# Will this change to a Trainium2 kernel pass its check?

The kernel runs 3 model parts in a row (eva02, sana, gemma270) on the 8 cores of one Trainium2 chip. It is written with Tile and Bass and kept as a source tree under src/, which a build step joins into one file. The check builds it, runs it in the instruction-level simulator with the race detector on, and compares the outputs with a reference. The source before the change passes.

## The change

~~~diff
--- a/src/common/turn.py
+++ b/src/common/turn.py
@@ -28,16 +28,22 @@
     mark = lane.mark(inst)
     m.bank_free(mark, bank)
     return mark
-def normalized(m, moments, x, x_at, z, out, pieces, scale, bias, again=()):
-    marks, done = {}, []
+def normal_blocks(m, moments, x, x_at, z, pieces):
+    ready, turned = [], []
     for ks, _, _ in pieces:
         a, b = ks[0] * 128, ks[-1] * 128 + 128
-        done.append(moments.rows(z[:, a:b], x[:, a:b], *(mark for at, mark in x_at if at < b)))
-    for (ks, bank, lane), ready in zip(pieces, done):
-        turned = blocks(m, bank, [z[:, k * 128 : (k + 1) * 128] for k in ks], [ready])
+        ready.append(moments.rows(z[:, a:b], x[:, a:b], *(mark for at, mark in x_at if at < b)))
+    for (ks, bank, _), mark in zip(pieces, ready):
+        turned.append(blocks(m, bank, [z[:, k * 128 : (k + 1) * 128] for k in ks], [mark]))
+    return turned
+def normal_out(m, turned, out, pieces, scale, bias, again=()):
+    marks = {}
+    for (ks, bank, lane), mark in zip(pieces, turned):
         places = [(i, k) for i, k in enumerate(ks)] + [(ks.index(b), k) for b, k in again if b in ks]
-        got = out_scaled(m, lane, bank, [(i * 128, out[:, k, :], scale(k), bias(k)) for i, k in places], turned)
+        got = out_scaled(m, lane, bank, [(i * 128, out[:, k, :], scale(k), bias(k)) for i, k in places], mark)
         marks |= {k: mark for (_, k), mark in zip(places, got)}
     in_turn = [k for together in zip_longest(*(ks for ks, _, _ in pieces)) for k in together if k is not None]
     return {k: marks[k] for k in in_turn + [k for _, k in again]}
+def normalized(m, moments, x, x_at, z, out, pieces, scale, bias, again=()):
+    return normal_out(m, normal_blocks(m, moments, x, x_at, z, pieces), out, pieces, scale, bias, again)
 
--- a/src/common/warm.py
+++ b/src/common/warm.py
@@ -4,4 +4,8 @@
     for _ in range(count):
         inst = m.nc.tensor.matmul(m.psum.bank(bank), m.const["hot"][:, 0, :], m.const["spare_row"], start=True, stop=True)
     m.bank_free(m.pe.mark(inst), bank)
+def while_coming(m, bank, mark):
+    sem, total, section = mark
+    for n in range(2, total, 2):
+        keep(m, bank, 1, (sem, n, section))
 
--- a/src/sana/layer.py
+++ b/src/sana/layer.py
@@ -12,11 +12,14 @@
     qkv.queries(m, L, cols)
     project.begin(m, L, rows, 0, 1)
     beside_state()
-def from_state(m, L, cols, rows, beside_norm):
+def from_state(m, L, rows, beside_norm):
     project.project(m, L, rows)
     back = beside_norm()
-    project.turned(m, L, cols)
-    m.stream.hold("s_down2", *L.h2T_at.values())
+    project.turn_own(m, L)
+    m.stream.hold("s_down2", L.h2T_turned[-1])
+    return back
+def sums(m, L, cols, rows, back):
+    project.share(m, L, cols)
     m.preload("Gelu_apprx_tanh")
     back()
     ffn.up(m, L, cols)
--- a/src/sana/project.py
+++ b/src/sana/project.py
@@ -32,10 +32,14 @@
         eps = m.const["eps_sana"] if c == C.CHUNKS - 1 else None
         L.x1_at.append((a, L.m2.leave(c, m.psum.bank(bank, C.CHUNK), L.x1[:, a:b], done, eps)))
         m.bank_free(L.x1_at[-1][1], bank)
-def turned(m, L, cols):
+PIECES = [((0, 1), 4), ((2, 3, 4), 6), ((5, 6, 7, 8), 5)]
+def pieces(m):
+    return [(ks, bank, lane) for (ks, bank), lane in zip(PIECES, (m.act, m.act, m.dve))]
+def turn_own(m, L):
+    L.h2T_turned = turn.normal_blocks(m, L.m2, L.x1, L.x1_at, L.z, pieces(m))
+def share(m, L, cols):
     m.act.wait(cols.ready)
     m.dve.wait(cols.ready)
-    pieces = [((0, 1), 4, m.act), ((2, 3, 4), 6, m.act), ((5, 6, 7, 8), 5, m.dve)]
-    L.h2T_at = turn.normalized(m, L.m2, L.x1, L.x1_at, L.z, L.hT, pieces, lambda k: cols.col("sana_g_m", k), lambda k: cols.col("sana_b_m", k))
+    L.h2T_at = turn.normal_out(m, L.h2T_turned, L.hT, pieces(m), lambda k: cols.col("sana_g_m", k), lambda k: cols.col("sana_b_m", k))
     L.peer_at = m.exchange.to_peer("s_hT", L.hT_peer, L.hT, list(L.h2T_at.values()))
 
--- a/src/schedule.py
+++ b/src/schedule.py
@@ -66,7 +66,7 @@
         attend.run(m, E, lambda i, bank: cache.turn_keys(m, G, (7, 8, 0, 1)[i], bank))
         m.preload("Sqrt")
         project.trade(m, E, rows)
-        warm.keep(m, 7, 5)
+        warm.while_coming(m, 7, E.recv_at)
         cols.turn(4)
         scols.turn(7)
         gcols.turn(6)
@@ -81,14 +81,15 @@
             return turn_keys([3], [7], m.act)
         there = []
         sana.to_state(m, S, scols, rows, E.y_at, beside_norm, lambda: gemma_tables.build(m, G, gcols))
-        m.stream.issue(upto="s_down1")
+        back = sana.from_state(m, S, rows, lambda: turn_keys((4, 5, 6), (7, 1, 2), m.dve, m.dve, m.dve))
+        m.stream.issue(upto="s_down3")
     with tc.manual_schedule(engines={mybir.EngineType.SP}):
         with m.section("y0_there"):
             m.exchange.await_at_first(there[0], y0_all)
         store(nc, m.pid, outs[0], y0_all, E.y)
-        with m.section("sana"):
-            sana.from_state(m, S, scols, rows, lambda: turn_keys((4, 5, 6), (7, 1, 2), m.dve, m.dve, m.dve))
-            m.stream.issue(upto="s_down3")
+        with m.section("sana_sums"):
+            sana.sums(m, S, scols, rows, back)
+            m.stream.issue(upto="g_q1k")
             load_cache(m, G, "v", [], [0])
             m.stream.issue()
         last_layer(m, S, G, outs, y1_all, rows)
~~~

## Review

The diff calls warm.while_coming with E.recv_at and splits the sana section of src/schedule.py in two around a manual section. Starting from that hunk: what surrounds it, which sections exist, and what is issued on the stream in which order?

~~~text
$ cat -n src/schedule.py | sed -n '40,119p'
40	    rows = consts.Rows(m, shelf, 2496)
41	    strided = consts.Strided(m, shelf, "eva02_g_a", "eva02_b_a")
42	    def turn_keys(groups, banks, *lanes):
43	        back = [cache.turn_keys(m, G, n, bank) for n, bank in zip(groups, banks)]
44	        return lambda: [write(lane) for write, lane in zip(back, lanes)]
45	    with m.section("eva02_sana"):
46	        consts.load(m, m.act)
47	        tokens.load_trig(m, E, m.act)
48	        tokens.load_tiles(m, E, lambda: strided.load(m.sp))
49	        m.preload("Sqrt")
50	        biases.clear()
51	        biases.load(m.sp)
52	        consts.build(m)
53	        hello = m.exchange.hello(m.const["ones_at"])
54	        eva02.begin(m, E)
55	        eva02.fill(m, E)
56	        eva02.projections(m, E, biases, strided)
57	        for x in (cols, scols, gcols, rows):
58	            x.clear()
59	        m.sp.wait(hello, m.exchange.sent["hT3"])
60	        small = [lambda: tokens.load_own(m, E), lambda: rows.load(m.sp, ROWS), lambda: cols.load(m.sp), lambda: scols.load(m.sp), lambda: gcols.load(m.sp)]
61	        for load, upto in zip(small, ("e_o0", "e_o1", "e_o2", "e_gate0", "e_up0")):
62	            m.stream.issue(upto=upto)
63	            load()
64	        load_cache(m, G, "k", [*E.z_at.values()])
65	        m.stream.issue(upto="e_up1")
66	        attend.run(m, E, lambda i, bank: cache.turn_keys(m, G, (7, 8, 0, 1)[i], bank))
67	        m.preload("Sqrt")
68	        project.trade(m, E, rows)
69	        warm.keep(m, 7, 5)
70	        cols.turn(4)
71	        scols.turn(7)
72	        gcols.turn(6)
73	        m.sp.wait(m.exchange.sent["mix"])
74	        m.stream.issue(upto="e_down3")
75	        take = lambda i, view, out, mark: norm_in.take(m, S, i, view, out, mark)
76	        at_end = lambda: sana_qkv.begin(m, rows, ("k", 0), ("k", 1))
77	        eva02.rest(m, E, cols, rows, take, lambda: turn_keys([2], [7], m.act), at_end)
78	        load_cache(m, G, "v", [E.v_done], [1])
79	        def beside_norm():
80	            there.append(m.exchange.to_first("y0", y0_all, E.y, [at for _, at in E.y_at]))
81	            return turn_keys([3], [7], m.act)
82	        there = []
83	        sana.to_state(m, S, scols, rows, E.y_at, beside_norm, lambda: gemma_tables.build(m, G, gcols))
84	        m.stream.issue(upto="s_down1")
85	    with tc.manual_schedule(engines={mybir.EngineType.SP}):
86	        with m.section("y0_there"):
87	            m.exchange.await_at_first(there[0], y0_all)
88	        store(nc, m.pid, outs[0], y0_all, E.y)
89	        with m.section("sana"):
90	            sana.from_state(m, S, scols, rows, lambda: turn_keys((4, 5, 6), (7, 1, 2), m.dve, m.dve, m.dve))
91	            m.stream.issue(upto="s_down3")
92	            load_cache(m, G, "v", [], [0])
93	            m.stream.issue()
94	        last_layer(m, S, G, outs, y1_all, rows)
95	def last_layer(m, S, G, outs, y1_all, rows):
96	    nc, wait, there = m.nc, m.exchange, []
97	    tail, cut = sana.finish(m, S, rows, G.y1_width), SANA.SPANS[2][0]
98	    with m.section("gemma270_scores"):
99	        m.preload("Sqrt")
100	        gemma.to_scores(m, G, tail, S.y_at, lambda: there.append(wait.to_first("y1", y1_all, S.y, S.y_at[0:3], slice(0, cut))))
101	    with m.section("gemma270_values"):
102	        gemma.from_scores(m, G, tail, lambda: wait.to_first("y1_last", y1_all, S.y, S.y_at[3:], slice(cut, None), there[0]))
103	    with m.section("y1_there"):
104	        wait.await_at_first(there[0], y1_all, 2)
105	    with m.section("gemma270_rest"):
106	        gemma.rest(m, G)
107	        wait.settle()
108	    for name, a, b in (("xm", 0, 80), ("parts", 80, 128)):
109	        with m.section(f"{name}_sent"):
110	            wait.pass_after(wait.sent[name], y1_all)
111	        store(nc, m.pid, outs[1], y1_all, S.y, a, b)
112	    nc.sync.dma_start(out=outs[2].rearrange("n (k d) -> (n k) d", d=128), in_=G.rows[0 : 16 * 5, :])
~~~

The diff moves from_state ahead of y0_there, which stands at src/schedule.py lines 85-88 of the listing, with y0 sent by m.exchange.to_first at line 80. From the names m.exchange and E.recv_at in that file and the diff: which semaphores, totals and waits does the exchange class set for received data, and what does await_at_first require?

~~~text
$ cat -n src/common/exchange.py | sed -n '1,80p'
1	from concourse.replica_groups import get_cc_xor_peer_info, get_hbm_peer
2	from src.common import order
3	from src.common.arena import FP32, WIDTH
4	ARMS, CORES = 128, 8
5	ENGINES = 8
6	def route_to_first(logical):
7	    peer = get_cc_xor_peer_info(logical, logical % CORES)
8	    mask, kept = peer.peer_dma_mask, 0
9	    for bit in range(16):
10	        if mask >> bit & 1 and kept.bit_count() < ENGINES:
11	            kept |= 1 << bit
12	    assert kept.bit_count() == ENGINES
13	    return peer.peer_pid, peer.peer_routing_id, kept
14	class Exchange:
15	    PAIR_ENGINES = 16
16	    def __init__(self, m):
17	        self.m = m
18	        self.at = 0
19	        self.sent = {}
20	    def box(self, name, shape, dtype):
21	        n = WIDTH[dtype]
22	        for d in shape[1:]:
23	            n *= d
24	        t = self.m.sbuf.place(name, shape, dtype, "mail", self.at)
25	        self.at += -(-n // 32) * 32
26	        return t
27	    def semaphores(self, name):
28	        return self.m.tc.alloc_semaphore(f"{name}_there"), self.m.tc.alloc_semaphore(f"{name}_here")
29	    def spread(self, name, out, in_, after, **pattern):
30	        m = self.m
31	        there, here = self.semaphores(name)
32	        m.pool.wait(*after)
33	        m.nc.gpsimd.remote_dma_broadcast_einops(out, in_, remote_sem=there, local_sem=here, **pattern)
34	        self.sent[name] = (here, m.nc.gpsimd.remote_dma_broadcast_local_sem_inc, None)
35	        return (there, 16, None)
36	    def hello(self, after):
37	        out = self.box("hello", [128, 8, 2], FP32)
38	        return self.spread("hello", out[0:16], self.m.const["zero"][0:16, 0:2], [after], repeat="R p c -> S p R c")
39	    def to_peer(self, name, out, in_, after):
40	        m, g = self.m, self.m.nc.gpsimd
41	        there, here = self.semaphores(name)
42	        m.pool.wait(*after)
43	        for arm in g.switch_core_id(n=ARMS):
44	            peer = get_hbm_peer(arm.pa)
45	            assert peer.peer_dma_mask.bit_count() == self.PAIR_ENGINES
46	            g.remote_dma(out, in_, there, here, peer.peer_pid, peer.peer_routing_id, peer.peer_dma_mask)
47	        self.sent[name] = (here, self.PAIR_ENGINES, None)
48	        return (there, self.PAIR_ENGINES, None)
49	    def to_first(self, name, whole, in_, after, cols=slice(None), there=None):
50	        m, g = self.m, self.m.nc.gpsimd
51	        there, here = there or m.tc.alloc_semaphore(f"{name}_there"), m.tc.alloc_semaphore(f"{name}_here")
52	        m.pool.wait(*after)
53	        for arm in g.switch_core_id(n=ARMS):
54	            rank = arm.logical % CORES
55	            if rank:
56	                g.remote_dma(order.blocks(whole)[rank][:, cols], in_[:, cols], there, here, *route_to_first(arm.logical))
57	            else:
58	                g.sem_inc(here, ENGINES)
59	        self.sent[name] = (here, ENGINES, None)
60	        m.named.append(whole)
61	        return there
62	    def await_at_first(self, there, whole, parts=1):
63	        m, s = self.m, self.m.nc.sync
64	        total = (CORES - 1) * ENGINES * parts
65	        s.wait_ge(there, (m.pid == 0) * total)
66	        s.clobber_nop([s.lower_ap(whole)])
67	        m.also[m.sp.mark(s.nop())] = [whole]
68	    def pass_after(self, mark, whole):
69	        m, s = self.m, self.m.nc.sync
70	        m.sp.wait(mark)
71	        s.keepalive_nop([s.lower_ap(whole)])
72	        m.also[m.sp.mark(s.nop())] = [whole]
73	    def settle(self, *arrivals):
74	        self.m.pool.wait(*self.sent.values(), *arrivals)
~~~

The result shows spread returning a mark of 16 with section None (src/common/exchange.py line 35). await_at_first waits for 56 on the first core when parts is 1, and for 0 elsewhere (lines 64-65). From project.trade and E.recv_at in src/schedule.py and the diff: is E.recv_at that mark, or one of to_peer?

~~~text
$ cat -n src/eva02/project.py | sed -n '1,50p'
1	from concourse import mybir
2	from src.common import dense, turn
3	from src.common.norm import Moments
4	from src.eva02 import config as C
5	OP = mybir.AluOpType
6	PIECES = ((0, 0, 512), (1, 512, 768), (2, 768, 1024))
7	def trade(m, L, rows):
8	    L.recv_at = m.exchange.spread("mix", L.recv, L.mixT, L.mixT_at, rearrange="R p (S t) -> S p R t")
9	    m.pe.wait(L.own_at)
10	    for bank, a, b in PIECES:
11	        dense.begin(m, bank, b - a, rows.row("eva02_b_o", a, b), (0, m.const["eye"], L.own[:, a:b]))
12	def project(m, L):
13	    marks = []
14	    for bank, a, b in PIECES:
15	        rhs = lambda k: m.stream.use(f"e_o{k // 3}")[:, k % 3, a:b]
16	        marks.append(dense.group(m, bank, b - a, lambda k: L.recv[:, k, :], rhs, range(8), None, lambda k: L.recv_at, first=False))
17	    for i in range(3):
18	        m.stream.done(f"e_o{i}", marks[-1])
19	    return marks
20	def moments(m, L, marks):
21	    L.mo, L.x1_at = Moments(m, L.ffn_shelf, "mo", len(PIECES)), []
22	    for i, (bank, a, b) in enumerate(PIECES):
23	        eps = m.const["eps"] if i == len(PIECES) - 1 else None
24	        L.x1_at.append((a, L.mo.leave(i, m.psum.bank(bank, b - a), L.x1[:, a:b], marks[i], eps)))
25	        m.bank_free(L.x1_at[-1][1], bank)
26	def turn_own(m, L, cols):
27	    m.act.wait(cols.ready)
28	    m.dve.wait(cols.ready)
29	    pieces = [((0, 1, 2), 2, m.act), ((3, 4, 5, 6, 7), 3, m.dve)]
30	    own = turn.normalized(m, L.mo, L.x1, L.x1_at, L.z, L.zT[0], pieces, lambda k: cols.col("eva02_g_m", k), lambda k: cols.col("eva02_b_m", k))
31	    L.z_read = m.pe.so_far
32	    peer = m.exchange.to_peer("zT", L.zT[1], L.zT[0], list(own.values()))
33	    L.zT_at = [own, dict.fromkeys(own, peer)]
~~~

The earlier result showed spread and to_peer both returning marks of 16 units. From warm.keep in the diff: where are the lane wait, bank_free, mark and hold defined?

~~~text
$ grep -rnE 'def (keep|wait|mark|bank_free|hold|issue|also|section|preload|load_cache|while_coming)\b|warm\.|recv_at|h2T_at|s_down|h2T' src
src/sana/mix.py:16:    warm.keep(m, 5, 3)
src/sana/mix.py:26:    warm.keep(m, 5, 4)
src/sana/layer.py:19:    m.stream.hold("s_down2", *L.h2T_at.values())
src/sana/project.py:39:    L.h2T_at = turn.normalized(m, L.m2, L.x1, L.x1_at, L.z, L.hT, pieces, lambda k: cols.col("sana_g_m", k), lambda k: cols.col("sana_b_m", k))
src/sana/project.py:40:    L.peer_at = m.exchange.to_peer("s_hT", L.hT_peer, L.hT, list(L.h2T_at.values()))
src/sana/plan.py:58:        out.append(Load(f"s_down{i}", parts))
src/sana/ffn.py:15:            ready = lambda k: L.h2T_at[k] if g == 0 else L.peer_at
src/sana/ffn.py:16:            done = dense.turned(m, bank, lambda k, t: t[:, k, :], lambda k: tokens[:, k, :], tiles, list(L.h2T_at), ready)
src/sana/ffn.py:32:    rhs = lambda k: m.stream.use_all(f"s_down{k // 3}", C.D)[rows(k), k % 3, cols]
src/sana/ffn.py:36:            m.stream.done(f"s_down{i}", mark)
src/schedule.py:69:        warm.keep(m, 7, 5)
src/schedule.py:84:        m.stream.issue(upto="s_down1")
src/schedule.py:91:            m.stream.issue(upto="s_down3")
src/common/warm.py:1:def keep(m, bank, count, *after):
src/common/stream.py:45:    def hold(self, name, *marks):
src/common/stream.py:47:    def issue(self, upto=None):
src/common/machine.py:12:    def mark(self, inst):
src/common/machine.py:19:    def wait(self, *marks):
src/common/machine.py:55:    def section(self, name):
src/common/machine.py:71:    def preload(self, function):
src/common/machine.py:75:    def bank_free(self, mark, *banks):
src/gemma270/plan.py:40:def load_cache(m, L, n, after, seqs=range(C.SEQS)):
src/eva02/layer.py:20:    warm.keep(m, 0, 7, m.const["hot_at"])
src/eva02/layer.py:25:    warm.keep(m, 0, 6)
src/eva02/layer.py:37:    warm.keep(m, 6, 6)
src/eva02/layer.py:45:    warm.keep(m, 6, 3)
src/eva02/layer.py:58:    warm.keep(m, 6, 2)
src/eva02/project.py:8:    L.recv_at = m.exchange.spread("mix", L.recv, L.mixT, L.mixT_at, rearrange="R p (S t) -> S p R t")
src/eva02/project.py:16:        marks.append(dense.group(m, bank, b - a, lambda k: L.recv[:, k, :], rhs, range(8), None, lambda k: L.recv_at, first=False))
~~~

src/eva02/project.py line 8 answers it: E.recv_at is the spread mark of 16 units, and line 16 has the projection wait for it. s_down2 is held in src/sana/layer.py line 19, and wait and mark stand in src/common/machine.py. From those lines: how does wait treat smaller counts and a section of None, and does it drop a wait already covered?

~~~text
$ cat -n src/common/machine.py | sed -n '1,80p'
1	from contextlib import contextmanager
2	from concourse import mybir
3	from src.common import arena
4	class Lane:
5	    def __init__(self, tc, engine, name):
6	        self.e = engine
7	        self.sem = tc.alloc_semaphore(f"{name}_count")
8	        self.n, self.seen, self.section = 0, {}, None
9	    def enter(self, section):
10	        self.n, self.section = 0, section
11	        self.seen = {k: v for k, v in self.seen.items() if k[1] is None}
12	    def mark(self, inst):
13	        inst.then_inc(self.sem, 1)
14	        self.n += 1
15	        return (self.sem, self.n, self.section)
16	    @property
17	    def so_far(self):
18	        return (self.sem, self.n, self.section)
19	    def wait(self, *marks):
20	        for m in marks:
21	            if isinstance(m, list):
22	                self.wait(*m)
23	            elif m is not None and m[2] in (None, self.section):
24	                sem, value, section = m
25	                key = (id(sem), section)
26	                if self.seen.get(key, 0) < value:
27	                    self.e.wait_ge(sem, value)
28	                    self.seen[key] = value
29	class Batch:
30	    def __init__(self, tc, name):
31	        self.sem = tc.alloc_semaphore(name)
32	        self.n = 0
33	    def add(self, lane, out, in_):
34	        lane.e.dma_start(out=out, in_=in_).then_inc(self.sem, 16)
35	        self.n += 16
36	    @property
37	    def all(self):
38	        return (self.sem, self.n, None)
39	class Machine:
40	    def __init__(self, tc, ins):
41	        nc = tc.nc
42	        self.tc, self.nc, self.ins = tc, nc, ins
43	        self.pe = Lane(tc, nc.tensor, "pe")
44	        self.act = Lane(tc, nc.scalar, "act")
45	        self.dve = Lane(tc, nc.vector, "dve")
46	        self.pool = Lane(tc, nc.gpsimd, "pool")
47	        self.sp = Lane(tc, nc.sync, "sp")
48	        self.lanes = (self.pe, self.act, self.dve, self.pool, self.sp)
49	        self.sbuf = arena.Sbuf(nc)
50	        self.psum = arena.Psum(nc)
51	        self.const = {}
52	        self.stream = None
53	        self.exchange = None
54	    @contextmanager
55	    def section(self, name):
56	        done = {}
57	        for lane in self.lanes:
58	            lane.enter(name)
59	        self.psum.free = [None] * 8
60	        before = {i.name for i in self.nc.all_instructions()}
61	        with self.tc.tile_critical(name=name, done=done):
62	            self.also, self.named = {}, []
63	            yield self
64	            body = [i for i in self.nc.all_instructions() if i.name not in before]
65	            mine = [*self.sbuf.touched(body), self.psum.t[:], *self.named]
66	            for lane in self.lanes[:4]:
67	                if lane.n:
68	                    done[(lane.sem, lane.n)] = mine
69	            for (sem, value, _), tensors in self.also.items():
70	                done[(sem, value)] = tensors
71	    def preload(self, function):
72	        self.nc.scalar.preload_act_table(getattr(mybir.ActivationFunctionType, function))
73	    def bank_wait(self, bank):
74	        self.pe.wait(self.psum.free[bank])
75	    def bank_free(self, mark, *banks):
76	        for b in banks:
77	            self.psum.free[b] = mark
~~~

The previous grep gave src/common/stream.py lines 45-47 for hold and issue. From the changed hold on s_down2 in the diff: what does a hold add to the issue of a load?

~~~text
$ cat -n src/common/stream.py | sed -n '1,80p'
1	from src.common import arena
2	from src.common.arena import BF16
3	def ktiles(w, a, b, rows=None):
4	    lo, hi = rows or (0, w.shape[0])
5	    return w[lo:hi, a:b].rearrange("(k p) n -> p k n", p=128)
6	class Load:
7	    def __init__(self, name, parts):
8	        self.name, self.parts = name, parts
9	        self.ready = self.freed = self.slot = None
10	        self.after = ()
11	class Stream:
12	    def __init__(self, m):
13	        self.m = m
14	        ring = m.sbuf.place("ring", [128, arena.SLOTS, arena.SLOT_BYTES // 2], BF16, "ring", 0)
15	        self.slots = [ring[:, i, :] for i in range(arena.SLOTS)]
16	        self.sems = [m.tc.alloc_semaphore(f"slot{i}") for i in range(arena.SLOTS)]
17	        self.level = [0] * arena.SLOTS
18	        self.loads, self.issued, self.by_name = [], 0, {}
19	    def plan(self, loads):
20	        for load in loads:
21	            i = len(self.loads)
22	            load.slot = i % arena.SLOTS
23	            self.level[load.slot] += 16 * len(load.parts)
24	            load.ready = (self.sems[load.slot], self.level[load.slot], None)
25	            self.loads.append(load)
26	            self.by_name[load.name] = load
27	    def view(self, load, part):
28	        at, shape, _ = load.parts[part]
29	        n = 1
30	        for d in shape[1:]:
31	            n *= d
32	        flat = self.slots[load.slot][0 : shape[0], at : at + n]
33	        return flat if len(shape) == 2 else flat.rearrange("p (a b) -> p a b", b=shape[2])
34	    def use(self, name, part=0):
35	        load = self.by_name[name]
36	        self.m.pe.wait(load.ready)
37	        return self.view(load, part)
38	    def use_all(self, name, n):
39	        load = self.by_name[name]
40	        self.m.pe.wait(load.ready)
41	        tiles = sum(shape[1] for _, shape, _ in load.parts)
42	        return self.slots[load.slot][:, 0 : tiles * n].rearrange("p (k n) -> p k n", n=n)
43	    def done(self, name, mark):
44	        self.by_name[name].freed = mark
45	    def hold(self, name, *marks):
46	        self.by_name[name].after = marks
47	    def issue(self, upto=None):
48	        lane = self.m.sp
49	        while self.issued < len(self.loads):
50	            i = self.issued
51	            load = self.loads[i]
52	            if i >= arena.SLOTS:
53	                lane.wait(self.loads[i - arena.SLOTS].freed)
54	            lane.wait(*load.after)
55	            for part, (_, _, source) in enumerate(load.parts):
56	                source = source(self.m) if callable(source) else source
57	                lane.e.dma_start(out=self.view(load, part), in_=source).then_inc(self.sems[load.slot], 16)
58	            self.issued += 1
59	            if load.name == upto:
60	                return
~~~

The previous grep gave src/sana/plan.py line 58 as the place of the s_down loads. From the s_down2 hold in the diff: which parts does s_down2 load, and where are the tiles z, x1 and hT placed?

~~~text
$ cat -n src/sana/plan.py | sed -n '1,80p'
1	import concourse.bass as bass
2	from src.common.arena import BF16, FP32, Shelf, region_start
3	from src.common.stream import Load, ktiles
4	from src.sana import config as C
5	Y0_AT = 27904
6	def weights(m, n, a, b):
7	    return lambda k: m.stream.use(f"s_{n}{k // 3}")[:, k % 3, a:b]
8	def read(m, n, mark):
9	    for i in range(3):
10	        m.stream.done(f"s_{n}{i}", mark)
11	class Plan:
12	    def __init__(self, m, y0):
13	        self.y0, self.y_at = y0, []
14	        assert y0.tensor.manual_sbuf_range[0] == region_start("work") + Y0_AT
15	        w = Shelf(m.sbuf, "s", "work")
16	        self.z = w.put("z", [128, C.D], BF16)
17	        self.hT = w.put("hT", [128, C.KT, 128], BF16)
18	        self.x1 = w.put("x1", [128, C.D], FP32)
19	        self.mix = w.put("mix", [128, C.D], BF16)
20	        self.mixT = w.put("mixT", [128, C.KT, 128], BF16)
21	        self.part = w.put("part", [128, 8 * C.SHARE], FP32)
22	        self.total = w.put("total", [128, C.SHARE], BF16)
23	        self.den = w.put("den", [128, 4, C.GROUPS], FP32)
24	        self.shelf = w
25	        mark = w.at + 1024
26	        w2 = Shelf(m.sbuf, "s", "work", mark)
27	        self.k = w2.put("k", [128, C.D], BF16)
28	        self.v = w2.put("v", [128, C.HEADS, C.WITH_SUM], BF16)
29	        self.qT = w2.put("qT", [128, C.KT, 128], BF16)
30	        assert w2.at <= Y0_AT, w2.at
31	        w3 = Shelf(m.sbuf, "s", "work", mark)
32	        self.hidT = w3.put("hidT", [128, 2, C.HID_KT, 128], BF16)
33	        self.y = w3.put("y", [128, C.D], BF16)
34	        self.sent = w3.put("sent", [128, C.D], BF16)
35	        assert w3.at <= Y0_AT, w3.at
36	        self.hT_peer = m.exchange.box("s_hT_peer", [128, C.KT, 128], BF16)
37	        self.part_peer = m.exchange.box("s_part_peer", [128, C.D], BF16)
38	        self.shares = m.exchange.box("s_shares", [128, 8, C.SHARE], FP32)
39	        self.state = m.exchange.box("s_state", [128, 8 * C.SHARE], BF16)
40	def loads(ins):
41	    w = {k: ins["sana_w_" + k] for k in ("q", "k", "v", "o", "mup", "mdown")}
42	    out = []
43	    for n in "kvqo":
44	        for i in range(3):
45	            out.append(Load(f"s_{n}{i}", [(0, [128, 3, C.D], ktiles(w[n][i * 384 : (i + 1) * 384, :], 0, C.D))]))
46	    up, down = (w[n][0 : C.D if n == "mup" else C.BOTH, 0 : C.BOTH if n == "mup" else C.D].rearrange("(k p) n -> p k n", p=128) for n in ("mup", "mdown"))
47	    mine = lambda m: m.pid % 2 * C.SHARED_KT
48	    for c, (a, b) in enumerate(C.UP):
49	        parts = [(0, [128, C.KT, b - a], lambda m, a=a, n=b - a: up[:, :, bass.ds(mine(m) * 128 + a, n)])]
50	        if c == len(C.UP) - 1:
51	            parts.append((C.KT * (b - a), [128, C.KT, C.REST], ktiles(w["mup"], C.BOTH, C.HIDDEN)))
52	        out.append(Load(f"s_up{c}", parts))
53	    for i in range(4):
54	        n = min(3, C.SHARED_KT - 3 * i)
55	        parts = [(0, [128, n, C.D], lambda m, i=i, n=n: down[:, bass.ds(mine(m) + 3 * i, n), :])]
56	        if i == 3:
57	            parts.append((n * C.D, [C.REST, 1, C.D], w["mdown"][C.BOTH : C.HIDDEN, :].unsqueeze(1)))
58	        out.append(Load(f"s_down{i}", parts))
59	    return out
~~~

wait skips marks of another section and otherwise waits for any count above the highest already waited for on that semaphore (src/common/machine.py lines 23-28), so while_coming in the diff waits for 2 to 14 of 16 on the spread semaphore. From that and remote_sem in src/common/exchange.py line 33: what do the docs say of waits on part of a remote semaphore?

~~~text
$ grep -rnE '(semaphore|sem).{0,80}(race|partial|intermediate|ambig|out of order|any order|unordered|exact)|(race|partial|ambig).{0,80}semaphore' docs
(library or docs, not printed)
~~~

The stream result shows that issue waits for the freed mark of the load SLOTS earlier (src/common/stream.py line 53), and a hold adds marks of its own. From y0_all in src/schedule.py and SLOTS: where are y0_all, ring and work placed?

~~~text
$ grep -rnE 'y0_all|y1_all|SLOTS|SLOT_BYTES|Shelf\(|\.place\(|region_start|Y0_AT|Y_AT|REGIONS|^ *"(work|ring|mail|cache)|bank_wait|h_peer' src
src/sana/mix.py:19:        m.bank_wait(j)
src/sana/plan.py:2:from src.common.arena import BF16, FP32, Shelf, region_start
src/sana/plan.py:5:Y0_AT = 27904
src/sana/plan.py:14:        assert y0.tensor.manual_sbuf_range[0] == region_start("work") + Y0_AT
src/sana/plan.py:15:        w = Shelf(m.sbuf, "s", "work")
src/sana/plan.py:26:        w2 = Shelf(m.sbuf, "s", "work", mark)
src/sana/plan.py:30:        assert w2.at <= Y0_AT, w2.at
src/sana/plan.py:31:        w3 = Shelf(m.sbuf, "s", "work", mark)
src/sana/plan.py:35:        assert w3.at <= Y0_AT, w3.at
src/sana/qkv.py:43:        m.bank_wait(bank)
src/schedule.py:26:    y0_all = nc.dram_tensor("y0_all", [1024, 1024], outs[0].dtype)[:, :]
src/schedule.py:27:    y1_all = nc.dram_tensor("y1_all", [1024, 1152], outs[0].dtype)[:, :]
src/schedule.py:34:    shelf = Shelf(m.sbuf, "c", "const")
src/schedule.py:35:    consts.place(m, shelf)
src/schedule.py:80:            there.append(m.exchange.to_first("y0", y0_all, E.y, [at for _, at in E.y_at]))
src/schedule.py:87:            m.exchange.await_at_first(there[0], y0_all)
src/schedule.py:88:        store(nc, m.pid, outs[0], y0_all, E.y)
src/schedule.py:94:        last_layer(m, S, G, outs, y1_all, rows)
src/schedule.py:95:def last_layer(m, S, G, outs, y1_all, rows):
src/schedule.py:100:        gemma.to_scores(m, G, tail, S.y_at, lambda: there.append(wait.to_first("y1", y1_all, S.y, S.y_at[0:3], slice(0, cut))))
src/schedule.py:102:        gemma.from_scores(m, G, tail, lambda: wait.to_first("y1_last", y1_all, S.y, S.y_at[3:], slice(cut, None), there[0]))
src/schedule.py:104:        wait.await_at_first(there[0], y1_all, 2)
src/schedule.py:110:            wait.pass_after(wait.sent[name], y1_all)
src/schedule.py:111:        store(nc, m.pid, outs[1], y1_all, S.y, a, b)
src/common/turn.py:7:    m.bank_wait(bank)
src/common/warm.py:3:    m.bank_wait(bank)
src/common/arena.py:5:SLOT_BYTES, SLOTS = 7168, 15
src/common/arena.py:6:REGIONS = {
src/common/arena.py:8:    "ring": SLOT_BYTES * SLOTS,
src/common/arena.py:10:    "mail": 15680,
src/common/arena.py:12:REGIONS["work"] = END - BASE - sum(REGIONS.values())
src/common/arena.py:13:def region_start(name):
src/common/arena.py:15:    for key, size in REGIONS.items():
src/common/arena.py:30:        assert offset % 32 == 0 and offset + n <= REGIONS[region], f"{name}: {offset}+{n} > {REGIONS[region]}"
src/common/arena.py:31:        at = region_start(region) + offset
src/common/arena.py:45:        t = self.sbuf.place(f"{self.prefix}_{name}", shape, dtype, self.region, self.at)
src/common/stream.py:14:        ring = m.sbuf.place("ring", [128, arena.SLOTS, arena.SLOT_BYTES // 2], BF16, "ring", 0)
src/common/stream.py:15:        self.slots = [ring[:, i, :] for i in range(arena.SLOTS)]
src/common/stream.py:16:        self.sems = [m.tc.alloc_semaphore(f"slot{i}") for i in range(arena.SLOTS)]
src/common/stream.py:17:        self.level = [0] * arena.SLOTS
(92 lines in all)
~~~

The last result lists placements in src/ and says nothing on partial semaphore counts. From the wait_ge that Lane.wait makes (src/common/machine.py line 27) under while_coming's counts 2 to 14: where does the library or its detector state which increments may meet a wait?

~~~text
$ grep -rnE '[Ss]emaphore race|SemaphoreRace|different increments|which increment|race detector.{0,60}(sem|wait)|[Ss]em.{0,60}race detector|ambiguous.{0,40}(wait|inc)|intermediate (value|count)|increments.{0,60}race' lib/concourse
(library or docs, not printed)
~~~

The SemaphoreRace class is declared at lib/concourse/race_detector.pyi line 42. From that line: does the text around it say whether a wait below the total, such as 2 of 16, is rejected when increments of several cores can meet it?

~~~text
$ cat -n lib/concourse/race_detector.pyi | sed -n '1,80p'
(library or docs, not printed)
~~~

That stub declares SemaphoreRace without a rule beside it. From while_coming in the diff: what do the docs say of a wait on part of a remote transfer's increments, and of a wait that concurrent increments could meet?

~~~text
$ grep -rnE 'wait.{0,120}(partial|part of|below the|less than|some of|before all|lower value|smaller|full total|whole total|concurrent|either|intermediate|proves?|first of)|(increments?|senders?).{0,100}(any order|either order|interleav|concurrent|unordered)|remote_sem.{0,100}wait' docs/trainium-docs
(library or docs, not printed)
~~~

The question on a wait for part of a remote total stays open. The other hazards were weighed on machine.py, stream.py, plan.py and exchange.py; several keep an unread part. Which outcome does the check give: does it reject the waits of 2 to 14 on mix_there?

## Verdict

1. The change moves from_state into section eva02_sana, leaves the scaled hT write in sana_sums, loosens the hold on s_down2, and replaces five warm matmuls by one after each wait for 2, 4, up to 14 on E.recv_at.
2. Work before y0_there: y0_all is in DRAM (schedule.py line 26) and its await is on SP (exchange.py lines 62-67). SBUF y0 starts at byte 27904 of the work region, and plan.py lines 30 and 35 keep the k, v, qT, hidT, y and sent tiles below it. No conflict was found.
3. Ring: issue still waits for the freed mark 15 loads earlier (stream.py line 53), and the hold keeps a PE mark of the same section. The freed marks of the s_down2 predecessor were not read; likely safe.
4. Banks 4, 6, 5 and 7, 1, 2 now carry data across a section boundary. Lane.wait skips foreign marks (machine.py line 23), but done names all of PSUM (lines 65-68). Whether back() frees its banks was not read.
5. Semaphore: spread returns (there, 16, None), and project waited for the full 16 (eva02/project.py line 16). Each of the new waits stops at a part of that total. The broadcast comes from several cores, and no line read orders their increments, so different increments can meet the wait for 2 up to 14. Nothing read states that the detector permits this. It weighs most, stays open, and likely comes out as a semaphore race.

Forecast: semaphore race.

## The check

~~~text
tile_stack_eva02_sana_gemma270.py: 43 modules, 2057 lines
E   concourse.bass_interp.WorkerRaceCondition: Worker process crashed during simulation: 1 (exit code 1), 2 (exit code 1), 3 (exit code 1), 4 (exit code 1), 5 (exit code 1), 6 (exit code 1), 7 (exit code 1), 8 (exit code 1)
E   Worker 1 raised bass_rust.SemaphoreRace: core 7 (I-2444) increments semaphore 151:mix_there from 2 to 4 and is ordered neither after PE (I-2455)'s wait for it >= 2 nor after core 0 (I-2444) (incremented it to 2), which that wait counted: on hardware it may land first and be what that wait saw instead.
E   (The other workers' errors are in this exception's `raised`, and on stderr.)
1 failed
~~~

## Finding the cause

The check answers the question: the detector rejects PE's wait for 2 on mix_there, since core 7's increment from 2 to 4 is ordered neither after that wait nor after core 0's. From the changed src/common/warm.py: what exact text does while_coming have, and what does keep do with its count and its after marks?

~~~text
$ cat -n src/common/warm.py | sed -n '1,12p'
1	def keep(m, bank, count, *after):
2	    m.pe.wait(*after)
3	    m.bank_wait(bank)
4	    for _ in range(count):
5	        inst = m.nc.tensor.matmul(m.psum.bank(bank), m.const["hot"][:, 0, :], m.const["spare_row"], start=True, stop=True)
6	    m.bank_free(m.pe.mark(inst), bank)
7	def while_coming(m, bank, mark):
8	    sem, total, section = mark
9	    for n in range(2, total, 2):
10	        keep(m, bank, 1, (sem, n, section))
~~~

The same check message names mix_there alone. From while_coming in the diff, the helper that issues those waits: which lines of src/ call it, so that a cure may drop it without leaving a caller?

~~~text
$ grep -rnE 'while_coming|recv_at|warm\.keep' src
src/sana/mix.py:16:    warm.keep(m, 5, 3)
src/sana/mix.py:26:    warm.keep(m, 5, 4)
src/schedule.py:69:        warm.while_coming(m, 7, E.recv_at)
src/common/warm.py:7:def while_coming(m, bank, mark):
src/eva02/layer.py:20:    warm.keep(m, 0, 7, m.const["hot_at"])
src/eva02/layer.py:25:    warm.keep(m, 0, 6)
src/eva02/layer.py:37:    warm.keep(m, 6, 6)
src/eva02/layer.py:45:    warm.keep(m, 6, 3)
src/eva02/layer.py:58:    warm.keep(m, 6, 2)
src/eva02/project.py:8:    L.recv_at = m.exchange.spread("mix", L.recv, L.mixT, L.mixT_at, rearrange="R p (S t) -> S p R t")
src/eva02/project.py:16:        marks.append(dense.group(m, bank, b - a, lambda k: L.recv[:, k, :], rhs, range(8), None, lambda k: L.recv_at, first=False))
~~~

The read shows while_coming spending seven warm matmuls behind waits for 2 to 14, and the grep shows src/schedule.py line 69 as its only caller in src/. Does the kernel pass when the seven matmuls run without those partial waits, with the projection's wait for 16 left as it is?

The message names mix_there, the remote semaphore that spread allocates at src/common/exchange.py line 31. Its total is 16 (line 35). The report has core 0 raise it to 2 and core 7 raise it from 2 to 4, and PE (I-2455) waits for 2. That wait comes from while_coming (src/common/warm.py lines 7-10), called by the change at src/schedule.py line 69 with E.recv_at. By the message, core 7's increment is ordered neither after that wait nor after core 0's increment, so it may land first and meet the wait for 2. The full wait for 16 at src/eva02/project.py line 16 needs all increments and has no such choice. The earlier keep made no partial waits.

~~~diff
--- a/src/common/warm.py
+++ b/src/common/warm.py
@@ -4,8 +4,4 @@
     for _ in range(count):
         inst = m.nc.tensor.matmul(m.psum.bank(bank), m.const["hot"][:, 0, :], m.const["spare_row"], start=True, stop=True)
     m.bank_free(m.pe.mark(inst), bank)
-def while_coming(m, bank, mark):
-    sem, total, section = mark
-    for n in range(2, total, 2):
-        keep(m, bank, 1, (sem, n, section))
 
--- a/src/schedule.py
+++ b/src/schedule.py
@@ -66,7 +66,7 @@
         attend.run(m, E, lambda i, bank: cache.turn_keys(m, G, (7, 8, 0, 1)[i], bank))
         m.preload("Sqrt")
         project.trade(m, E, rows)
-        warm.while_coming(m, 7, E.recv_at)
+        warm.keep(m, 7, 7)
         cols.turn(4)
         scols.turn(7)
         gcols.turn(6)
~~~

The SemaphoreRace on mix_there should disappear, since PE waits for 16 alone on it. The moved Sana work and the issue of s_down3 in eva02_sana likely pass too, although the bank release in turn_keys and the ring predecessors were not read.

~~~text
tile_stack_eva02_sana_gemma270.py: 43 modules, 2053 lines
Relative error of output 0 in the simulator: 4.591e-03
Relative error of output 1 in the simulator: 4.178e-03
Relative error of output 2 in the simulator: 5.570e-03
1 passed
~~~

The fix was run again with one part left out at a time (lines of the changed kernel):
- src/common/warm.py:7: not needed, the check passes without it.
- src/schedule.py:69: needed, the last part left.

What is left of the fix, which passes:

~~~diff
--- a/src/schedule.py
+++ b/src/schedule.py
@@ -66,7 +66,7 @@
         attend.run(m, E, lambda i, bank: cache.turn_keys(m, G, (7, 8, 0, 1)[i], bank))
         m.preload("Sqrt")
         project.trade(m, E, rows)
-        warm.while_coming(m, 7, E.recv_at)
+        warm.keep(m, 7, 7)
         cols.turn(4)
         scols.turn(7)
         gcols.turn(6)
~~~

## Why

In src/common/warm.py the added while_coming made PE wait for 2, 4 and so on up to 14 on mix_there, whose mark from spread in src/common/exchange.py has the total 16. The check raised SemaphoreRace: core 7's increment from 2 to 4 was ordered neither after PE's wait for 2 nor after core 0's increment to 2, which that wait counted. With src/schedule.py line 69 as warm.keep(m, 7, 7), seven matmuls without these waits, and the rest of the change kept, the check passed. That isolates the partial waits as a group; no run tried the higher counts separately. In these runs the version with PE's waits for part of the mix_there total failed, while the source before the change and the version that passed have the projection wait for the full 16.

Read before the verdict: src/schedule.py:40-119, src/common/exchange.py:1-80, src/eva02/project.py:1-50, src/common/machine.py:1-80, src/common/stream.py:1-80, src/sana/plan.py:1-80, lib/concourse/race_detector.pyi:1-80.
